# Will this change to a Trainium2 kernel pass its check?

The kernel runs 3 model parts in a row (ditxl, bertb, codegen350) on the 8 cores of one Trainium2 chip. It is written with Tile and Bass and kept as a source tree under src/, which a build step joins into one file. The check builds it, runs it in the instruction-level simulator with the race detector on, and compares the outputs with a reference. The source before the change passes.

## The change

~~~diff
--- a/src/common/attn.py
+++ b/src/common/attn.py
@@ -105,22 +105,22 @@
         maximum(k, a, 1, i)
         t_tile(k, a, 0, i)
         exp(k, a, 0, i)
+        if i == 0 and first:
+            first()
+        if i == 2 and second:
+            second()
         if i:
             pv(k, a, 0, i - 1)
-    if first:
-        first()
+    if third:
+        third()
     row(k, a, 1, 0)
     empty_row(k, a, 1, 0, k.dve)
     pv(k, a, 0, n - 1)
     row(k, a, 1, 1)
     empty_row(k, a, 1, 1, k.dve)
-    if second:
-        second()
     for i in range(n):
         t_tile(k, a, 1, i)
         exp(k, a, 1, i)
-        if i == 1 and third:
-            third()
         if i:
             pv(k, a, 1, i - 1)
         else:
--- a/src/ditxl/heads.py
+++ b/src/ditxl/heads.py
@@ -8,7 +8,7 @@
 def run(k):
     a, s, pe = heads(k), k.s, k.pe
     tile = lambda i: (attn.s_tile(k, a, 0, i), attn.maximum(k, a, 0, i))
-    b0, b1 = a.o_banks
+    bank = a.o_banks[1]
     qkv.tokens(k)
     columns.columns(k, 4)
     qkv.turn(k, 0)
@@ -28,5 +28,8 @@
     attn.row(k, a, 0, 0)
     attn.empty_row(k, a, 0, 0, k.act)
     pe.wait_ge(s.qv_act, 2)
-    attn.second_half(k, a, lambda: mod.second_sums(k, b1), lambda: mod.second_rest(k, b1), lambda: (columns.second_biases(k), mod.second_rows(k, b0)))
+    mod.second_sums(k, bank)
+    attn.second_half(
+        k, a, lambda: mod.second_rest(k, bank), lambda: (columns.second_biases(k), mod.second_rows(k, bank)),
+        lambda: pe.wait_ge(s.md_dve, 9))
 
--- a/src/ditxl/mod.py
+++ b/src/ditxl/mod.py
@@ -82,7 +82,6 @@
     rest(k, k.bank(bank), k.t.d_wm2b, c.M2, c.WM2 + 1, k.t.d_m2, 4)
 def second_rows(k, bank):
     t = k.t
-    k.pe.wait_ge(k.s.at_mix, 2)
     rows(k, k.bank(bank), c.M2, t.d_m2, t.d_m2r, 4, 7)
     exchange.gather(k, t.d_m2a[:], t.d_m2r[:], k.s.x_m2, "R b f -> S b R f")
 def second_total(k, bank):
~~~

## Review

The diff moves the three callbacks of attn.second_half earlier and drops a wait on at_mix in second_rows. What do the helpers of second_half in src/common/attn.py wait on, and which banks do they use?

~~~text
$ cat -n src/common/attn.py | sed -n '1,80p'
1	from src.common.kernel import ACT, ALU, AX
2	class Heads:
3	    def __init__(self, n, e, aug, scale, slots, o_banks, qT, kT, vA, pT, nmax, rec, mix, base):
4	        self.n, self.e, self.aug, self.scale, self.slots, self.o_banks = n, e, aug, scale, slots, o_banks
5	        self.qT, self.kT, self.vA, self.pT, self.nmax, self.rec, self.mix = qT, kT, vA, pT, nmax, rec, mix
6	        self.b = base
7	def slot(k, a, r):
8	    return k.bank(a.slots[r % 3], 2 if a.n > 4 else 1)
9	def spans(a):
10	    return [(x, min(512, 128 * a.n - x)) for x in range(0, 128 * a.n, 512)]
11	def s_tile(k, a, h, i):
12	    s, pe, n, b = k.s, k.pe, a.n, a.b
13	    if h == 0 and i >= 3:
14	        pe.wait_ge(s.at_max, b["max"] + i - 2)
15	    elif h == 1 and i == 0:
16	        pe.wait_ge(s.at_max, b["max"] + n - 1)
17	    elif h == 1 and i == 1:
18	        pe.wait_ge(s.at_row, b["row"] + 1 + (n > 4))
19	    elif h == 1:
20	        pe.wait_ge(s.at_exp, b["exp"] + i - 1)
21	    r = i if h == 0 else n + 1 + 2 * i
22	    ps = slot(k, a, r)
23	    for x, w in spans(a):
24	        last = pe.matmul(ps[:, x : x + w], a.qT[h][:, 128 * i : 128 * i + 128], a.kT[h][:, x : x + w], start=True, stop=True)
25	    last.then_inc(s.at_pe, 1)
26	def maximum(k, a, h, i):
27	    s, dve, n = k.s, k.dve, a.n
28	    r = i if h == 0 else n + 1 + 2 * i
29	    dve.wait_ge(s.at_pe, a.b["pe"] + seen(a, r))
30	    dve.reduce_max(a.nmax[:, h * n + i : h * n + i + 1], slot(k, a, r)[:, : 128 * n], axis=AX.X, negate=True).then_inc(s.at_max, 1)
31	def parts(a):
32	    return (0, 4, a.n) if a.n > 4 else (0, 0, a.n)
33	def row(k, a, h, p):
34	    s, pe, n, b = k.s, k.pe, a.n, a.b
35	    r = n if h == 0 else 3 * n + 1
36	    first, last = parts(a)[p : p + 2]
37	    if p == 0 and h == 0:
38	        pe.wait_ge(s.at_max, b["max"] + n - 2)
39	    elif p == 0:
40	        pe.wait_ge(s.at_exp, b["exp"] + n - 1)
41	    if first == last:
42	        return
43	    pe.wait_ge(s.at_max, b["max"] + n * h + last)
44	    ps = slot(k, a, r)
45	    for i in range(first, last):
46	        mm = pe.matmul(ps[a.aug : a.aug + 1, 128 * i : 128 * i + 128], a.nmax[:, h * n + i : h * n + i + 1], k.t.ident[:], start=True, stop=True)
47	    mm.then_inc(s.at_pe, 1)
48	def empty_row(k, a, h, p, engine):
49	    n = a.n
50	    r = n if h == 0 else 3 * n + 1
51	    first, last = (128 * x for x in parts(a)[p : p + 2])
52	    if first == last:
53	        return
54	    engine.wait_ge(k.s.at_pe, a.b["pe"] + seen(a, r) - 1 + (p == 1))
55	    out, ps = a.qT[h][a.aug : a.aug + 1, first:last], slot(k, a, r)[a.aug : a.aug + 1, first:last]
56	    done = engine.copy(out, ps) if engine is k.act else engine.tensor_copy(out, ps)
57	    done.then_inc(k.s.at_row, 1)
58	def seen(a, r):
59	    more = a.n > 4
60	    return r + 1 + more * ((r >= a.n) + (r >= 3 * a.n + 1))
61	def t_tile(k, a, h, i):
62	    s, pe, n, b = k.s, k.pe, a.n, a.b
63	    if i == 0:
64	        pe.wait_ge(s.at_row, b["row"] + (h + 1) * (1 + (n > 4)))
65	    if h == 0:
66	        pe.wait_ge(s.at_max, b["max"] + n + i)
67	    elif i == 1:
68	        pe.wait_ge(s.at_exp, b["exp"] + n)
69	    elif i >= 3:
70	        pe.wait_ge(s.at_exp, b["exp"] + n + i - 2)
71	    r = n + 2 + 2 * i if h == 0 else 3 * n + 2 + i
72	    ps = slot(k, a, r)
73	    for x, w in spans(a):
74	        last = pe.matmul(ps[:, x : x + w], a.kT[h][:, 128 * i : 128 * i + 128], a.qT[h][:, x : x + w], start=True, stop=True)
75	    last.then_inc(s.at_pe, 1)
76	def exp(k, a, h, i):
77	    s, act, n = k.s, k.act, a.n
78	    r = n + 2 + 2 * i if h == 0 else 3 * n + 2 + i
79	    act.wait_ge(s.at_pe, a.b["pe"] + seen(a, r))
80	    act.activation(a.pT[:, h, i, :], slot(k, a, r)[:, : 128 * n], ACT.Exp, scale=a.scale).then_inc(s.at_exp, 1)
~~~

s_tile and t_tile wait on at_max, at_row and at_exp; row at h=1 and p=0 waits at_exp n-1. The O banks were not among these lines. In the rest of src/common/attn.py, how does pv use a.o_banks, and what increments at_mix?

~~~text
$ cat -n src/common/attn.py | sed -n '81,140p'
81	def pv(k, a, h, i):
82	    s, pe, n = k.s, k.pe, a.n
83	    pe.wait_ge(s.at_exp, a.b["exp"] + h * n + i + 1)
84	    w = a.e + 1
85	    o = k.bank(a.o_banks[h])
86	    for j in range(n):
87	        last = pe.matmul(o[:, w * j : w * j + w], a.pT[:, h, i, 128 * j : 128 * j + 128], a.vA[:, i, h, :w], start=i == 0 and j == 0, stop=i == n - 1, skip_group_check=True)
88	    if i == n - 1:
89	        last.then_inc(s.at_pv, 1)
90	def finish(k, a, h):
91	    s, dve, n, w = k.s, k.dve, a.n, a.e + 1
92	    o = k.bank(a.o_banks[h])[:, : n * w].rearrange("p (j w) -> p j w", w=w)
93	    dve.wait_ge(s.at_pv, a.b["pv"] + h + 1)
94	    if h == 1:
95	        dve.wait_ge(s.at_mix, a.b["mix"] + 2)
96	    dve.reciprocal(a.rec[:], o[:, :, a.e : a.e + 1]).then_inc(s.at_mix, 1)
97	    dve.wait_ge(s.at_mix, a.b["mix"] + 2 * h + 1)
98	    dve.tensor_mul(a.mix[:, :, a.e * h : a.e * h + a.e], o[:, :, : a.e], a.rec[:].to_broadcast([128, n, a.e])).then_inc(s.at_mix, 1)
99	def second_half(k, a, first=None, second=None, third=None):
100	    n = a.n
101	    row(k, a, 0, 1)
102	    empty_row(k, a, 0, 1, k.act)
103	    for i in range(n):
104	        s_tile(k, a, 1, i)
105	        maximum(k, a, 1, i)
106	        t_tile(k, a, 0, i)
107	        exp(k, a, 0, i)
108	        if i:
109	            pv(k, a, 0, i - 1)
110	    if first:
111	        first()
112	    row(k, a, 1, 0)
113	    empty_row(k, a, 1, 0, k.dve)
114	    pv(k, a, 0, n - 1)
115	    row(k, a, 1, 1)
116	    empty_row(k, a, 1, 1, k.dve)
117	    if second:
118	        second()
119	    for i in range(n):
120	        t_tile(k, a, 1, i)
121	        exp(k, a, 1, i)
122	        if i == 1 and third:
123	            third()
124	        if i:
125	            pv(k, a, 1, i - 1)
126	        else:
127	            finish(k, a, 0)
128	    pv(k, a, 1, n - 1)
129	    finish(k, a, 1)
~~~

The slot waits are known and the O banks are still open. The diff also edits src/ditxl/mod.py: what do second_sums, rest and rows write and wait on, and on which engine?

~~~text
$ cat -n src/ditxl/mod.py | sed -n '1,80p'
1	from src.common import exchange
2	from src.common.kernel import ACT, ALU, BF
3	from src.common.setup import IDENT
4	from src.common.stream import RING
5	from src.ditxl import config as c
6	def cond(k, bank):
7	    t, s = k.t, k.s
8	    k.pe.wait_ge(s.su_pool, IDENT)
9	    k.pe.wait_ge(s.rows_m, 32)
10	    ps = k.bank(bank, dt=BF)[:, :2]
11	    k.pe.transpose(ps, t.d_cond[:], t.ident[:2, :2]).then_inc(s.md_pe, 1)
12	    k.dve.wait_ge(s.md_pe, 1)
13	    k.dve.tensor_copy(t.d_cc[:], ps).then_inc(s.md_dve, 1)
14	    k.act.wait_ge(s.md_dve, 1)
15	    k.act.activation(t.d_th[:], t.d_cc[:], ACT.Tanh, scale=0.5).then_inc(s.md_act, 1)
16	    k.dve.wait_ge(s.md_dve, 1)
17	    k.dve.tensor_scalar(t.d_half[:], t.d_cc[:], 0.5, None, ALU.mult).then_inc(s.md_dve, 1)
18	def silu(k):
19	    t, s = k.t, k.s
20	    k.dve.wait_ge(s.md_dve, 2)
21	    k.dve.wait_ge(s.md_act, 1)
22	    k.dve.scalar_tensor_tensor(t.d_silu[:], t.d_th[:], 1.0, t.d_half[:], ALU.add, ALU.mult).then_inc(s.md_dve, 1)
23	def sums(k, ps, w, blocks, load):
24	    t, s, pe = k.t, k.s, k.pe
25	    pe.wait_ge(k.ring[load % RING], 16 * (load // RING + 1))
26	    pe.wait_ge(s.md_dve, 3)
27	    for b in blocks:
28	        pe.matmul(ps[:, b : b + 1], w[:, 128 * b : 128 * b + 128], t.d_silu[:, 0:1], start=b == 0, stop=False, skip_group_check=True)
29	def rest(k, ps, w, n, load, mine, pe_at):
30	    t, s, pe, dve = k.t, k.s, k.pe, k.dve
31	    pe.wait_ge(k.ring[load % RING], 16 * (load // RING + 1))
32	    for b in range(n):
33	        last = pe.matmul(ps[:, b : b + 1], w[:, 128 * b : 128 * b + 128], t.d_silu[:16, 1:2], start=False, stop=True, skip_group_check=True)
34	    last.then_inc(s.md_pe, 1)
35	    dve.wait_ge(s.md_pe, pe_at + 1)
36	    dve.tensor_copy(mine[:], ps[:, :n]).then_inc(s.md_dve, 1)
37	def rows(k, ps, n, mine, out, pe_at, dve_at):
38	    t, s, pe, dve = k.t, k.s, k.pe, k.dve
39	    pe.wait_ge(s.md_dve, dve_at + 1)
40	    pe.wait_ge(s.su_pool, IDENT + 1)
41	    pe.matmul(ps[:n, :128], mine[:], t.ident_f[:], start=True, stop=True).then_inc(s.md_pe, 1)
42	    dve.wait_ge(s.md_pe, pe_at + 2)
43	    dve.tensor_copy(out[:], ps[:n, :128]).then_inc(s.md_dve, 1)
44	    k.pool.wait_ge(s.md_dve, dve_at + 2)
45	def total(k, bank, n, every, sem, dve_at):
46	    t, s, pe = k.t, k.s, k.pe
47	    pe.wait_ge(sem, exchange.RECV)
48	    pe.wait_ge(s.md_dve, dve_at + 2)
49	    for r in range(8):
50	        last = pe.matmul(k.bank(bank)[:, :n], every[:, r, :], t.ident_f[:n, :n], start=r == 0, stop=r == 7)
51	    last.then_inc(s.md_pe, 1)
52	def first(k, bank):
53	    t, ps = k.t, k.bank(bank)
54	    sums(k, ps, t.d_wm1, range(c.M1), c.WM1)
55	    rest(k, ps, t.d_wm1b, c.M1, c.WM1 + 1, t.d_m1, 1)
56	    rows(k, ps, c.M1, t.d_m1, t.d_m1r, 1, 3)
57	    exchange.gather(k, t.d_m1a[:], t.d_m1r[:], k.s.x_m1, "R b f -> S b R f")
58	def first_total(k, bank):
59	    total(k, bank, c.M1, k.t.d_m1a, k.s.x_m1, 3)
60	def first_columns(k, bank):
61	    t, s, dve = k.t, k.s, k.dve
62	    ps = k.bank(bank)
63	    dve.wait_ge(s.md_pe, 4)
64	    dve.wait_ge(s.b1_dve, 1)
65	    dve.tensor_add(t.d_sh1[:], ps[:, 0:9], t.d_b1[:, 0:9]).then_inc(s.md_dve, 1)
66	    dve.tensor_add(t.d_sc1[:], ps[:, 9:18], t.d_b1[:, 9:18]).then_inc(s.md_dve, 1)
67	def apply_first(k):
68	    t, s, dve, act = k.t, k.s, k.dve, k.act
69	    dve.wait_ge(s.md_dve, 7)
70	    dve.wait_ge(s.ln_ev, c.NT)
71	    act.wait_ge(s.md_dve, 7)
72	    act.wait_ge(s.ln_ev, c.NT)
73	    for j in range(c.KC):
74	        sc, sh = t.d_sc1[:, j : j + 1], t.d_sh1[:, j : j + 1]
75	        if j % 3 == 2:
76	            act.activation(t.d_hT[:, j, :], t.d_xT[:, j, :], ACT.Identity, bias=sh, scale=sc).then_inc(s.md_ha, 1)
77	        else:
78	            dve.tensor_scalar(t.d_hT[:, j, :], t.d_xT[:, j, :], sc, sh, ALU.mult, ALU.add).then_inc(s.md_h, 1)
79	def second_sums(k, bank):
80	    sums(k, k.bank(bank), k.t.d_wm2, range(c.M2), c.WM2)
~~~

Lines 85 and 87 put pv(h) on a.o_banks[h], and finish raises at_mix on DVE. In mod.py second_sums waits for a ring load and md_dve 3, rows copies on DVE. Open hazards: b1 shared by d_m2 sums, transposed rows and pv(1); the md_dve 9 count; ring loads or DVE order blocking. What do second_rows, second_total and the rest of mod.py do after line 80?

~~~text
$ cat -n src/ditxl/mod.py | sed -n '81,130p'
81	def second_rest(k, bank):
82	    rest(k, k.bank(bank), k.t.d_wm2b, c.M2, c.WM2 + 1, k.t.d_m2, 4)
83	def second_rows(k, bank):
84	    t = k.t
85	    k.pe.wait_ge(k.s.at_mix, 2)
86	    rows(k, k.bank(bank), c.M2, t.d_m2, t.d_m2r, 4, 7)
87	    exchange.gather(k, t.d_m2a[:], t.d_m2r[:], k.s.x_m2, "R b f -> S b R f")
88	def second_total(k, bank):
89	    t, s, dve = k.t, k.s, k.dve
90	    total(k, bank, c.M2, t.d_m2a, s.x_m2, 7)
91	    b = t.d_cols
92	    dve.wait_ge(s.md_pe, 7)
93	    dve.wait_ge(s.co_dve, 3)
94	    dve.tensor_add(t.d_mod[:].rearrange("p m f -> p (m f)"), k.bank(bank)[:, : c.M2], t.d_bm[:]).then_inc(s.md_dve, 1)
95	    dve.wait_ge(s.md_dve, 10)
96	    dve.tensor_mul(t.d_mbo[:], t.d_mod[:, 0, :], b[:, c.B_O : c.B_O + 9]).then_inc(s.md_dve, 1)
97	    dve.tensor_mul(t.d_mbd[:], t.d_mod[:, 3, :], b[:, c.B_DOWN : c.B_DOWN + 9]).then_inc(s.md_dve, 1)
~~~

The diff's last arguments come from src/ditxl/heads.py. What precedes second_half there, and which offsets and banks does the Heads object carry?

~~~text
$ cat -n src/ditxl/heads.py | sed -n '1,40p'
1	from src.common import attn
2	from src.ditxl import config as c
3	from src.ditxl import columns, mod, qkv
4	def heads(k):
5	    t = k.t
6	    zero = dict(pe=0, max=0, row=0, exp=0, pv=0, mix=0)
7	    return attn.Heads(c.NT, c.E, c.AUG, c.SCALE, (0, 2, 6), (4, 5), (t.d_qT0, t.d_qT1), (t.d_kT0, t.d_kT1), t.d_vA, t.d_pT, t.d_nmax, t.d_rec, t.d_mix, zero)
8	def run(k):
9	    a, s, pe = heads(k), k.s, k.pe
10	    tile = lambda i: (attn.s_tile(k, a, 0, i), attn.maximum(k, a, 0, i))
11	    b0, b1 = a.o_banks
12	    qkv.tokens(k)
13	    columns.columns(k, 4)
14	    qkv.turn(k, 0)
15	    qkv.empty_turn(k, k.act, 0, 0), qkv.empty_turn(k, k.dve, 1, 0)
16	    qkv.turn(k, 1)
17	    qkv.empty_turn(k, k.act, 0, 1), qkv.empty_turn(k, k.act, 1, 1)
18	    pe.wait_ge(s.qt_dve, 1)
19	    tile(0)
20	    pe.wait_ge(s.qt_act, 2)
21	    tile(1)
22	    pe.wait_ge(s.qt_act, 3)
23	    tile(2)
24	    pe.wait_ge(s.co_dve, 1)
25	    qkv.v(k, 0)
26	    tile(3), tile(4), tile(5)
27	    qkv.v(k, 1)
28	    attn.row(k, a, 0, 0)
29	    attn.empty_row(k, a, 0, 0, k.act)
30	    pe.wait_ge(s.qv_act, 2)
31	    attn.second_half(k, a, lambda: mod.second_sums(k, b1), lambda: mod.second_rest(k, b1), lambda: (columns.second_biases(k), mod.second_rows(k, b0)))
~~~

The waits on md_dve, md_pe and at_mix, the ring counts and the callers of second_half decide the hazards named before. Where in src/ do these names occur?

~~~text
$ grep -rnE 'md_dve|md_pe|at_mix|ring\[|second_(half|sums|rest|rows|total|biases)|o_banks|heads\.run|d_wm2|d_m2|WM2' src
src/ditxl/down.py:12:                pe.wait_ge(k.ring[i % RING], 16 * (i // RING + 1))
src/ditxl/stats.py:8:    dve.wait_ge(k.ring[i % RING], 16 * (i // RING + 1))
src/ditxl/config.py:14:X, WM1, WK, WO, WUP, WDN, WM2, XO = (0, 1, 4, 5, 6, 7), 2, 8, 9, 11, 12, 14, 16
src/ditxl/plan.py:14:        ("d_m2", [128, M2], F32, "qkv", "attn"), ("d_m2r", [M2, 128], F32, "qkv", "attn"),
src/ditxl/plan.py:24:    w, _ = run(xt[0][3], ("d_wm2", [128, 128 * M2], BF, "qkv", "attn"), ("d_wm2b", [16, 128 * M2], BF, "qkv", "attn"))
src/ditxl/plan.py:41:    blocks, _ = run(mid, ("d_m1a", [M1, 8, 128], F32, "load", "ln1"), ("d_m2a", [M2, 8, 128], F32, "load", "attn"))
src/ditxl/columns.py:19:def second_biases(k):
src/ditxl/mod.py:11:    k.pe.transpose(ps, t.d_cond[:], t.ident[:2, :2]).then_inc(s.md_pe, 1)
src/ditxl/mod.py:12:    k.dve.wait_ge(s.md_pe, 1)
src/ditxl/mod.py:13:    k.dve.tensor_copy(t.d_cc[:], ps).then_inc(s.md_dve, 1)
src/ditxl/mod.py:14:    k.act.wait_ge(s.md_dve, 1)
src/ditxl/mod.py:16:    k.dve.wait_ge(s.md_dve, 1)
src/ditxl/mod.py:17:    k.dve.tensor_scalar(t.d_half[:], t.d_cc[:], 0.5, None, ALU.mult).then_inc(s.md_dve, 1)
src/ditxl/mod.py:20:    k.dve.wait_ge(s.md_dve, 2)
src/ditxl/mod.py:22:    k.dve.scalar_tensor_tensor(t.d_silu[:], t.d_th[:], 1.0, t.d_half[:], ALU.add, ALU.mult).then_inc(s.md_dve, 1)
src/ditxl/mod.py:25:    pe.wait_ge(k.ring[load % RING], 16 * (load // RING + 1))
src/ditxl/mod.py:26:    pe.wait_ge(s.md_dve, 3)
src/ditxl/mod.py:31:    pe.wait_ge(k.ring[load % RING], 16 * (load // RING + 1))
src/ditxl/mod.py:34:    last.then_inc(s.md_pe, 1)
src/ditxl/mod.py:35:    dve.wait_ge(s.md_pe, pe_at + 1)
src/ditxl/mod.py:36:    dve.tensor_copy(mine[:], ps[:, :n]).then_inc(s.md_dve, 1)
src/ditxl/mod.py:39:    pe.wait_ge(s.md_dve, dve_at + 1)
src/ditxl/mod.py:41:    pe.matmul(ps[:n, :128], mine[:], t.ident_f[:], start=True, stop=True).then_inc(s.md_pe, 1)
src/ditxl/mod.py:42:    dve.wait_ge(s.md_pe, pe_at + 2)
src/ditxl/mod.py:43:    dve.tensor_copy(out[:], ps[:n, :128]).then_inc(s.md_dve, 1)
src/ditxl/mod.py:44:    k.pool.wait_ge(s.md_dve, dve_at + 2)
src/ditxl/mod.py:48:    pe.wait_ge(s.md_dve, dve_at + 2)
src/ditxl/mod.py:51:    last.then_inc(s.md_pe, 1)
src/ditxl/mod.py:63:    dve.wait_ge(s.md_pe, 4)
src/ditxl/mod.py:65:    dve.tensor_add(t.d_sh1[:], ps[:, 0:9], t.d_b1[:, 0:9]).then_inc(s.md_dve, 1)
src/ditxl/mod.py:66:    dve.tensor_add(t.d_sc1[:], ps[:, 9:18], t.d_b1[:, 9:18]).then_inc(s.md_dve, 1)
src/ditxl/mod.py:69:    dve.wait_ge(s.md_dve, 7)
src/ditxl/mod.py:71:    act.wait_ge(s.md_dve, 7)
src/ditxl/mod.py:79:def second_sums(k, bank):
src/ditxl/mod.py:80:    sums(k, k.bank(bank), k.t.d_wm2, range(c.M2), c.WM2)
src/ditxl/mod.py:81:def second_rest(k, bank):
src/ditxl/mod.py:82:    rest(k, k.bank(bank), k.t.d_wm2b, c.M2, c.WM2 + 1, k.t.d_m2, 4)
src/ditxl/mod.py:83:def second_rows(k, bank):
src/ditxl/mod.py:85:    k.pe.wait_ge(k.s.at_mix, 2)
src/ditxl/mod.py:86:    rows(k, k.bank(bank), c.M2, t.d_m2, t.d_m2r, 4, 7)
(87 lines in all)
~~~

In mod.py md_dve reaches 9 at the copy to d_m2r, and o_banks is (4, 5), so the new code puts sums, rest and rows on bank 5. second_biases at columns.py:19 also moves earlier and is unread. What does it read, write and wait on?

~~~text
$ cat -n src/ditxl/columns.py | sed -n '1,45p'
1	from src.common.kernel import ALU, BF
2	from src.ditxl import config as c
3	from src.ditxl.load import ROW_DMAS
4	def first_biases(k, bank):
5	    t, s = k.t, k.s
6	    k.pe.wait_ge(s.rows_1, 16)
7	    ps = k.bank(bank, dt=BF)[:, : c.M1]
8	    k.pe.transpose(ps, t.d_rows1[:], t.ident[: c.M1, : c.M1]).then_inc(s.b1_pe, 1)
9	    k.dve.wait_ge(s.b1_pe, 1)
10	    k.dve.tensor_scalar(t.d_b1[:, 9:18], ps[:, 9:18], 1.0, None, ALU.add)
11	    k.dve.tensor_copy(t.d_b1[:, 0:9], ps[:, 0:9]).then_inc(s.b1_dve, 1)
12	def columns(k, bank):
13	    t, s = k.t, k.s
14	    k.pe.wait_ge(s.rows_d, 16 * ROW_DMAS)
15	    ps = k.bank(bank, dt=BF)[:, : c.ROWS]
16	    k.pe.transpose(ps, t.d_rows[:], t.ident[: c.ROWS, : c.ROWS]).then_inc(s.co_pe, 1)
17	    k.dve.wait_ge(s.co_pe, 1)
18	    k.dve.tensor_copy(t.d_cols[:], ps).then_inc(s.co_dve, 1)
19	def second_biases(k):
20	    t, s = k.t, k.s
21	    k.dve.wait_ge(s.co_dve, 1)
22	    k.dve.tensor_copy(t.d_bm[:], t.d_cols[:, 0:36]).then_inc(s.co_dve, 1)
23	    k.dve.wait_ge(s.co_dve, 2)
24	    k.dve.tensor_scalar(t.d_bm[:, 18:27], t.d_cols[:, 18:27], 1.0, None, ALU.add).then_inc(s.co_dve, 1)
~~~

The md_dve 8 and 9 increments come from rest and rows; where the loads of WM2 are issued and who else calls heads.run and second_total is still open. Which lines of src/ name the ring, the loads, co_dve or the phase calls?

~~~text
$ grep -rnE 'mod\.|heads\.run|heads\(|columns\.|stream\.|RING|c\.WM2|co_dve|co_pe|schedule|\.loads?\(|x_m2' src
src/main.py:5:from src.schedule import program
src/ditxl/down.py:3:from src.common.stream import RING
src/ditxl/down.py:12:                pe.wait_ge(k.ring[i % RING], 16 * (i // RING + 1))
src/ditxl/stats.py:3:from src.common.stream import RING
src/ditxl/stats.py:8:    dve.wait_ge(k.ring[i % RING], 16 * (i // RING + 1))
src/ditxl/columns.py:16:    k.pe.transpose(ps, t.d_rows[:], t.ident[: c.ROWS, : c.ROWS]).then_inc(s.co_pe, 1)
src/ditxl/columns.py:17:    k.dve.wait_ge(s.co_pe, 1)
src/ditxl/columns.py:18:    k.dve.tensor_copy(t.d_cols[:], ps).then_inc(s.co_dve, 1)
src/ditxl/columns.py:21:    k.dve.wait_ge(s.co_dve, 1)
src/ditxl/columns.py:22:    k.dve.tensor_copy(t.d_bm[:], t.d_cols[:, 0:36]).then_inc(s.co_dve, 1)
src/ditxl/columns.py:23:    k.dve.wait_ge(s.co_dve, 2)
src/ditxl/columns.py:24:    k.dve.tensor_scalar(t.d_bm[:, 18:27], t.d_cols[:, 18:27], 1.0, None, ALU.add).then_inc(s.co_dve, 1)
src/ditxl/mod.py:4:from src.common.stream import RING
src/ditxl/mod.py:25:    pe.wait_ge(k.ring[load % RING], 16 * (load // RING + 1))
src/ditxl/mod.py:31:    pe.wait_ge(k.ring[load % RING], 16 * (load // RING + 1))
src/ditxl/mod.py:80:    sums(k, k.bank(bank), k.t.d_wm2, range(c.M2), c.WM2)
src/ditxl/mod.py:82:    rest(k, k.bank(bank), k.t.d_wm2b, c.M2, c.WM2 + 1, k.t.d_m2, 4)
src/ditxl/mod.py:87:    exchange.gather(k, t.d_m2a[:], t.d_m2r[:], k.s.x_m2, "R b f -> S b R f")
src/ditxl/mod.py:90:    total(k, bank, c.M2, t.d_m2a, s.x_m2, 7)
src/ditxl/mod.py:93:    dve.wait_ge(s.co_dve, 3)
src/ditxl/own.py:2:from src.common.stream import RING
src/ditxl/own.py:8:        pe.wait_ge(k.ring[i % RING], 16 * (i // RING + 1))
src/ditxl/up.py:3:from src.common.stream import RING
src/ditxl/up.py:9:        pe.wait_ge(k.ring[c.WUP % RING], 16 * (c.WUP // RING + 1))
src/ditxl/load.py:1:from src.common.stream import RING, issue, issue_by_rank
src/ditxl/load.py:11:    k.act.wait_ge(k.ring[x % RING], 16 * (x // RING + 1))
src/ditxl/load.py:47:    issue(k, c.WM2, [(t.d_wm2[:], wm[0:128, one:]), (t.d_wm2b[:], wm[128:144, one:])])
src/ditxl/qkv.py:2:from src.common.stream import RING
src/ditxl/qkv.py:19:    pe.wait_ge(k.ring[c.WK % RING], 16 * (c.WK // RING + 1))
src/ditxl/qkv.py:60:    engine.wait_ge(s.co_dve, 1)
src/ditxl/heads.py:4:def heads(k):
src/ditxl/heads.py:9:    a, s, pe = heads(k), k.s, k.pe
src/ditxl/heads.py:13:    columns.columns(k, 4)
src/ditxl/heads.py:24:    pe.wait_ge(s.co_dve, 1)
src/ditxl/heads.py:31:    attn.second_half(k, a, lambda: mod.second_sums(k, b1), lambda: mod.second_rest(k, b1), lambda: (columns.second_biases(k), mod.second_rows(k, b0)))
src/ditxl/oproj.py:4:from src.common.stream import RING
src/ditxl/oproj.py:30:            pe.wait_ge(k.ring[i % RING], 16 * (i // RING + 1))
src/schedule.py:17:    mod.silu(k)
src/schedule.py:19:    columns.first_biases(k, 6)
src/schedule.py:20:    mod.first(k, 7)
(67 lines in all)
~~~

columns.py:19-24 uses DVE alone, waits co_dve and writes d_bm without a bank; second_total waits for co_dve 3 before it reads d_bm (mod.py:93-94). schedule.py:17-20 places mod.silu and mod.first. Which bank does second_total get, and what comes before and after heads.run?

~~~text
$ cat -n src/schedule.py | sed -n '1,60p'
1	from concourse import mybir
2	from src.bertb import ff, qkv as bqkv
3	from src.bertb import heads as bheads
4	from src.bertb import oproj as boproj
5	from src.bertb import out as bout
6	from src.codegen350 import ff as cff
7	from src.codegen350 import keys, rot, scores
8	from src.codegen350 import qkv as cqkv
9	from src import stream_order as stream
10	from src.codegen350.load import COUNTS
11	from src.plan import FIRST, LOADED, SCORES, SECOND, SUM
12	from src.common import exchange, setup
13	from src.common.warm import warm
14	from src.ditxl import columns, down, heads, ln1, load, mod, oproj, out, own, qkv, up
15	BF, ACT = mybir.dt.bfloat16, mybir.ActivationFunctionType
16	def first_vectors(k):
17	    mod.silu(k)
18	    load.short_rows(k)
19	    columns.first_biases(k, 6)
20	    mod.first(k, 7)
21	    load.late_rows(k)
22	def start(k):
23	    k.act.preload_act_table_set("exp_and_others")
24	    setup.constants(k)
25	    load.early(k)
26	    qkv.fixed(k)
27	    mod.cond(k, 7)
28	    k.act.preload_act_table_set("natural_log_exp_and_others")
29	    ln1.ln1(k, lambda: first_vectors(k), lambda: mod.first_total(k, 7))
30	    mod.first_columns(k, 7)
31	    mod.apply_first(k)
32	def ditxl(k):
33	    heads.run(k)
34	    oproj.send_mix(k)
35	    mod.second_total(k, 4)
36	    own.own_rows(k, 4)
37	    bqkv.columns(k, 4)
38	    warm(k, 6, 4)
39	    oproj.project(k, 0), oproj.ln2_start(k, 0), oproj.ln2_end(k, 0), oproj.send_h2(k, 0)
40	    oproj.project(k, 1)
41	    up.up(k, 0)
42	    oproj.ln2_start(k, 1)
43	    up.up(k, 1)
44	    oproj.ln2_end(k, 1), oproj.send_h2(k, 1)
45	    k.act.preload_act_table(ACT.Gelu_apprx_tanh)
46	    up.up(k, 2)
47	    bqkv.fixed(k)
48	    down.residual(k, 0)
49	    down.down(k, 0, 0, 6)
50	    down.down(k, 0, 6, 9)
51	    down.total(k, 0, 0), bqkv.hand_over(k, 0)
52	    down.total(k, 0, 1), bqkv.hand_over(k, 1)
53	    for m in range(2):
54	        up.late(k, m, m + 1), up.gelu(k, 1, m, m + 1)
55	    k.act.preload_act_table_set("natural_log_exp_and_others")
56	def bertb(k):
57	    bqkv.products(k), bqkv.empty(k)
58	    bheads.run(k, lambda: (down.total(k, 0, 2), boproj.residual(k)))
59	    boproj.send_mix(k, 8)
60	    up.late(k, 2, 3)
~~~

heads.py:12-27 puts qkv.tokens and qkv.v before second_half; whether they write or still read bank 5 is open, as is what qv_act 2 covers. Which banks and waits does src/ditxl/qkv.py use?

~~~text
$ cat -n src/ditxl/qkv.py | sed -n '1,75p'
1	from src.common.kernel import ACT, ALU
2	from src.common.stream import RING
3	from src.ditxl import config as c
4	TILE_BANK = (6, 7, 0, 1, 2, 3)
5	V_BANK = (4, 5)
6	TURN_BANK = ((6, 0), (2, 6))
7	def fixed(k):
8	    t, s, pool = k.t, k.s, k.pool
9	    todo = [(t.d_vA[:, :, :, c.E : c.E + 1], 1.0)] + [(v[64:128, :], 0.0) for v in (t.d_qT0, t.d_kT0, t.d_qT1, t.d_kT1)]
10	    todo += [(v[c.AUG : c.AUG + 1, :], 1.0) for v in (t.d_kT0, t.d_kT1)]
11	    pool.wait_ge(s.su_pool, 9)
12	    for i, (out, value) in enumerate(todo):
13	        pool.wait_ge(s.su_fix, i)
14	        pool.memset(out, value).then_inc(s.su_fix, 1)
15	FIXED = 7
16	def tokens(k):
17	    t, s, pe = k.t, k.s, k.pe
18	    pe.wait_ge(s.w_q, 16)
19	    pe.wait_ge(k.ring[c.WK % RING], 16 * (c.WK // RING + 1))
20	    for j in range(c.KC):
21	        pe.wait_ge((s.md_h, s.md_h, s.md_ha)[j % 3], (2 * (j // 3) + 1, 2 * (j // 3) + 2, j // 3 + 1)[j % 3])
22	        for n in range(c.NT):
23	            last = pe.matmul(k.bank(TILE_BANK[n])[:, :288], t.d_hT[:, j, 128 * n : 128 * n + 128], t.d_wqkv[:, 0:2, j, :], start=j == 0, stop=j == c.KC - 1)
24	            if j == c.KC - 1:
25	                last.then_inc(s.qk_pe, 1)
26	    for n in range(c.NT):
27	        engine, done = ((k.act, s.qk_act), (k.dve, s.qk_dve))[n % 2]
28	        engine.wait_ge(s.qk_pe, n + 1)
29	        src = k.bank(TILE_BANK[n])[:, :288]
30	        (engine.copy(t.d_qk[:, n, :], src) if engine is k.act else engine.tensor_copy(t.d_qk[:, n, :], src)).then_inc(done, 1)
31	def v(k, u):
32	    t, s, pe, act = k.t, k.s, k.pe, k.act
33	    if u == 0:
34	        pe.wait_ge(s.w_v, 16)
35	    ps = k.bank(V_BANK[u])
36	    for i in range(3):
37	        for j in range(c.KC):
38	            n = 128 * (3 * u + i)
39	            last = pe.matmul(ps[:, 144 * i : 144 * i + 144], t.d_hT[:, j, n : n + 128], t.d_wqkv[:, 2, j, :], start=j == 0, stop=j == c.KC - 1)
40	    last.then_inc(s.qv_pe, 1)
41	    act.wait_ge(s.qv_pe, u + 1)
42	    act.copy(t.d_vA[:, 3 * u : 3 * u + 3, :, : c.E], ps[:, :432].rearrange("p (i h e) -> p i h e", i=3, h=2)).then_inc(s.qv_act, 1)
43	def turn(k, h):
44	    t, s, pe = k.t, k.s, k.pe
45	    pe.wait_ge(s.qk_act, 3)
46	    pe.wait_ge(s.qk_dve, 3)
47	    for i in range(2):
48	        if (h, i) == (1, 1):
49	            pe.wait_ge(s.qt_act, 1)
50	        ps = k.bank(TURN_BANK[h][i], 2)
51	        for n in range(c.NT):
52	            at = 144 * i + c.E * h
53	            last = pe.matmul(ps[: c.E, 128 * n : 128 * n + 128], t.d_qk[:, n, at : at + c.E], t.ident[:], start=True, stop=True)
54	        last.then_inc(s.qt_pe, 1)
55	def empty_turn(k, engine, i, h):
56	    t, s = k.t, k.s
57	    out = ((t.d_qT0, t.d_qT1), (t.d_kT0, t.d_kT1))[i][h][: c.E, :]
58	    at = (c.B_Q, c.B_K)[i] + h
59	    ps, bias = k.bank(TURN_BANK[h][i], 2)[: c.E, : c.T], t.d_cols[: c.E, at : at + 1]
60	    engine.wait_ge(s.co_dve, 1)
61	    engine.wait_ge(s.su_fix, FIXED)
62	    engine.wait_ge(s.qt_pe, 2 * h + i + 1)
63	    if engine is k.act:
64	        engine.activation(out, ps, ACT.Identity, bias=bias).then_inc(s.qt_act, 1)
65	    else:
66	        engine.tensor_scalar(out, ps, bias, None, ALU.add).then_inc(s.qt_dve, 1)
~~~

qkv.py:41-42 closes bank 5: its copy raises qv_act, and PE waits for 2 at heads.py:30. schedule.py:35 gives second_total bank 4, read by finish(0); the dropped at_mix wait stood before it on PE. Does oproj.send_mix, called between, make PE wait for at_mix?

~~~text
$ cat -n src/ditxl/oproj.py | sed -n '1,50p'
1	from src.common import exchange
2	from src.common.kernel import ALU, BF
3	from src.common.norm_t import Norm, affine, center, copies, mean_pe, scaled, variance
4	from src.common.stream import RING
5	from src.ditxl import config as c
6	PE, DVE, ACT = 6, 15, 6
7	TURN = (0, 4)
8	GROUP = ((1, 2, 3), (5, 0, 4))
9	STATS = ((6, 7), (5, 0))
10	def send_mix(k):
11	    t, s = k.t, k.s
12	    k.pool.wait_ge(s.at_mix, 4)
13	    for u, h in enumerate(c.HALVES):
14	        exchange.scatter(k, t.d_mr[:, u], t.d_mix[64 * h : 64 * h + 64], (s.x_mix0, s.x_mix1)[u], "R (S a) j f -> S (a j) R f")
15	def project(k, u):
16	    t, s, pe, dve = k.t, k.s, k.pe, k.dve
17	    mr = t.d_mr[:, u].rearrange("p r f -> p (r f)")
18	    ps = k.bank(TURN[u], dt=BF)[:, : c.KC * c.L].rearrange("p (f l) -> p f l", l=c.L)
19	    pe.wait_ge((s.x_mix0, s.x_mix1)[u], exchange.RECV)
20	    if u == 0:
21	        pe.wait_ge(s.bc_dve, 1)
22	    for f in range(c.KC):
23	        last = pe.transpose(ps[:, f, :], mr[:, 128 * f : 128 * f + 128], t.ident[: c.L, : c.L])
24	    last.then_inc(s.op_pe, 1)
25	    dve.wait_ge(s.op_pe, PE * u + 1)
26	    dve.tensor_tensor(t.d_mT[:, u], ps, t.d_cols[:, c.B_V : c.B_V + 9].unsqueeze(2).to_broadcast([128, c.KC, c.L]), ALU.add).then_inc(s.op_dve, 1)
27	    pe.wait_ge(s.op_dve, DVE * u + 1)
28	    if u == 0:
29	        for i in (c.WO, c.WO + 1):
30	            pe.wait_ge(k.ring[i % RING], 16 * (i // RING + 1))
31	    for g in range(3):
32	        out = k.bank(GROUP[u][g])
33	        for m in range(3):
34	            f = 3 * g + m
35	            for j in range(c.KC):
36	                last = pe.matmul(out[:, c.L * m : c.L * m + c.L], t.d_wo[:, j, 128 * f : 128 * f + 128], t.d_mT[:, u, j, :], start=j == 0, stop=j == c.KC - 1)
37	        last.then_inc(s.op_pe, 1)
38	        dve.wait_ge(s.op_pe, PE * u + 2 + g)
39	        for m in range(3):
40	            f = 3 * g + m
41	            last = dve.scalar_tensor_tensor(t.d_r[:, u, f, :], out[:, c.L * m : c.L * m + c.L], t.d_mod[:, 0, f : f + 1], t.d_xb[:, u, f, :], ALU.mult, ALU.add)
42	        last.then_inc(s.op_dve, 1)
43	def ln2(k, u):
44	    t, s = k.t, k.s
45	    base = {"pe": PE * u + 4, "dve": DVE * u + 1, "act": ACT * u}
46	    return Norm(t.d_r[:, u], t.d_rb[:, u], t.d_c[:, u], t.d_sq[:, u], t.d_rstd[:, u], t.d_t[:, u], t.eps6[:], c.D, STATS[u], (s.op_pe, s.op_dve, s.op_act), base)
47	def ln2_start(k, u):
48	    m = ln2(k, u)
49	    copies(k, m, 3), mean_pe(k, m, 3), center(k, m, 3)
50	def ln2_end(k, u):
~~~

No: oproj.py:12 puts the at_mix wait on pool, so PE gets none there. Before bank 4 is overwritten, total waits on PE for x_m2 at mod.py:47 and md_dve 9 at mod.py:48. Does exchange.gather order its sends, and so x_m2, after anything other than the pool wait for md_dve 9?

~~~text
$ cat -n src/common/exchange.py | sed -n '1,60p'
1	from concourse.replica_groups import CoreAddress, get_dma_mask_from_physical, logical_to_physical_core_id
2	RECV = 16
3	SENT = 16
4	TO0 = 4
5	def gather(k, every, mine, sem, pattern, sent=None):
6	    k.pool.remote_dma_broadcast_einops(every, mine, sem, sent or k.s.sent, repeat=pattern)
7	def scatter(k, every, mine, sem, pattern, sent=None):
8	    k.pool.remote_dma_broadcast_einops(every, mine, sem, sent or k.s.sent, rearrange=pattern)
9	def to_rank0(k, dst_of, src, sem, sent, own):
10	    for arm in k.pool.switch_core_id(n=128):
11	        rank = arm.logical % 8
12	        if rank == 0:
13	            k.pool.dma_start(dst_of(0), src).then_inc(own, 16)
14	            continue
15	        here = logical_to_physical_core_id(arm.logical)
16	        there = logical_to_physical_core_id(arm.logical - rank)
17	        mask, engines = get_dma_mask_from_physical(here, there), 0
18	        for bit in range(16):
19	            if mask >> bit & 1 and bin(engines).count("1") < TO0:
20	                engines |= 1 << bit
21	        peer = CoreAddress.from_physical(there)
22	        k.pool.remote_dma(dst_of(rank), src, sem, sent, peer.pnc, peer.rid, engines)
23	def wait_rank0(engine, sems, sends, sent, own):
24	    for arm in engine.switch_core_id(n=128):
25	        if arm.logical % 8:
26	            engine.wait_ge(sent, sends * TO0)
27	            continue
28	        engine.wait_ge(own, 16 * sends)
29	        for sem in sems:
30	            engine.wait_ge(sem, 7 * TO0)
~~~

exchange.py:5-6 shows one broadcast on pool with no further wait, so x_m2 follows the pool wait for md_dve 9 at mod.py:44, which now precedes finish(0). The hazard on bank 4 is thus open and likely fires. Not read, so left open: ring issue order (load.py, stream.py) and d_bm's neighbours in plan.py. How does the check end?

## Verdict

1. The change runs second_sums before the first loop, second_rest at i=0 and second_biases with second_rows at i=2. Rows move from bank 4 to bank 5, and PE loses its wait for at_mix 2 (mod.py:85).
2. Bank 5 holds. Its V copy raises qv_act, awaited at heads.py:30 before the sums. PE waits for md_dve 8 before rows (mod.py:39) and for md_dve 9 before pv(1).
3. The numbers md_pe 5, 6 and md_dve 8, 9 keep their order. DVE meets each wait after the PE work that it needs in the listed order.
4. Bank 4 loses its guard. finish(0) reads o_banks[0], bank 4, on DVE (attn.py:96, 98). schedule.py:35 then gives bank 4 to second_total, whose PE matmuls overwrite it (mod.py:50). Before, PE had waited for at_mix 2, raised by the last of those reads.
5. Now total waits for x_m2 and md_dve 9 (mod.py:47-48). md_dve 9 comes from the rows copy, which DVE issues before finish(0), and x_m2 from the gather that follows it. exchange.py:5-6 puts no wait in the gather. send_mix waits for at_mix 4 on pool only (oproj.py:12). PE waits after finish(0) in second_half concern at_exp, raised by ACT. Nothing orders PE after the reads.
6. Left open, unread: ring issue order and d_bm placement in plan.py; likely harmless. The bank 4 race weighs most: data race.

Forecast: data race.

## The check

~~~text
tile_stack_ditxl_bertb_codegen350.py: 43 modules, 1851 lines
E   concourse.bass_interp.WorkerRaceCondition: Worker process crashed during simulation: 1 (exit code 1), 3 (exit code 1), 5 (exit code 1), 6 (exit code 1), 7 (exit code 1)
E   Worker 1 raised bass_rust.PsumBankConflict: PSUM bank conflict (core 0): PE WRITE(banks) and the earlier DVE READ(banks) both use PSUM bank 4, partitions 0-31, and nothing orders them: the earlier instruction is DVE instruction #70 and engine PE is only synchronized with DVE instructions through #68. Two engines may not access one 2048-byte PSUM bank within the same 32-partition quadrant at the same time, reads included and whether or not their bytes overlap (here partitions 0-127 on DVE and 0-127 on PE): the bank is one single-ported RAM per partition and the hardware does not arbitrate. On trn2 the NEFF runs to completion and NRT reports TRAINIUM_NC_ERROR_TYPE_PSUM_COLLISION (NRT_EXEC_COMPLETED_WITH_ERR, code 1004), a colliding read can return corrupted data and a colliding Activation or DVE write is mostly dropped; measured for every pairing of a PE write, an Activation read or write and a DVE read or write in one block, clean across quadrants and across banks. Order the two with a semaphore wait, or put them on different banks. (neuron-cc's scheduler fences such pairs, in a p
E   Prior Instruction I-2250 : DVE TensorTensor wait:S[at_mix]>=1 out=[dt.bfloat16@timed_kernel/d_mix_180_set:[[864, 128], [144, 6], [1, 72]]] in=[dt.float32@banks_set+2048:[[4096, 128], [73, 6], [1, 72]], dt.float32@timed_kernel/d_rec_122_set:[[6, 128], [1, 6], [0, 72]]] op=AluOpType.mult  update:S[at_mix]++1 layer=timed_kernel
E   Current Instruction I-2327 :  PE Matmult wait:S[md_dve]>=9 out=[dt.float32@banks_set+2048:[[4096, 128], [1, 36]]] in=[dt.float32@timed_kernel/ident_f_96_set:[[128, 36], [1, 36]], dt.float32@timed_kernel/d_m2a_191_set:[[1024, 36], [1, 128]]] start_tensor_calc=True stop_tensor_calc=False tile_size=(64, 128) tile_position=(0, 0)  layer=timed_kernel
E   Prior READ AP: PhysicalAccessPattern(ap=[[4096, 128], [73, 6], [1, 72]], offset=2048, dtype=dt.float32, dynamic_ap_info=None, memref='banks', memsetref='banks_set', shape_register=None, bass_ap=None)
E   Current WRITE AP: PhysicalAccessPattern(ap=[[4096, 128], [1, 36]], offset=2048, dtype=dt.float32, dynamic_ap_info=None, memref='banks', memsetref='banks_set', shape_register=None, bass_ap=None)
E   Prior Instruction Traceback:
E     File "test_sim_stack_ditxl_bertb_codegen350.py", line 1161, in test_tile_stack_ditxl_bertb_codegen350
E       _rtest()
E     File "test_sim_stack_ditxl_bertb_codegen350.py", line 867, in test_tile_stack_ditxl_bertb_codegen350
E       _ret = tile_stack_ditxl_bertb_codegen350_kernel(tc, ins, outs)
E     File "src/main.py:27, in tile_stack_ditxl_bertb_codegen350_kernel
E       schedule__program(k)
E     File "src/schedule.py:152, in schedule__program
E       schedule__ditxl(k)
E     File "src/schedule.py:33, in schedule__ditxl
E       ditxl_heads__run(k)
E     File "src/ditxl/heads.py:32, in ditxl_heads__run
E       common_attn__second_half(
E     File "src/common/attn.py:127, in common_attn__second_half
E       common_attn__finish(k, a, 0)
E     File "src/common/attn.py:98, in common_attn__finish
E       dve.tensor_mul(a.mix[:, :, a.e * h : a.e * h + a.e], o[:, :, : a.e], a.rec[:].to_broadcast([128, n, a.e])).then_inc(s.at_mix, 1)
E   Current Instruction Traceback:
E     File "test_sim_stack_ditxl_bertb_codegen350.py", line 1161, in test_tile_stack_ditxl_bertb_codegen350
E       _rtest()
E     File "test_sim_stack_ditxl_bertb_codegen350.py", line 867, in test_tile_stack_ditxl_bertb_codegen350
E       _ret = tile_stack_ditxl_bertb_codegen350_kernel(tc, ins, outs)
E     File "src/main.py:27, in tile_stack_ditxl_bertb_codegen350_kernel
E       schedule__program(k)
E     File "src/schedule.py:152, in schedule__program
E       schedule__ditxl(k)
E     File "src/schedule.py:35, in schedule__ditxl
E       ditxl_mod__second_total(k, 4)
E     File "src/ditxl/mod.py:89, in ditxl_mod__second_total
E       ditxl_mod__total(k, bank, ditxl_config__M2, t.d_m2a, s.x_m2, 7)
E     File "src/ditxl/mod.py:50, in ditxl_mod__total
E       last = pe.matmul(k.bank(bank)[:, :n], every[:, r, :], t.ident_f[:n, :n], start=r == 0, stop=r == 7)
E   (The other workers' errors are in this exception's `raised`, and on stderr.)
1 failed
~~~

## Finding the cause

The message names DVE's TensorTensor of attn.py:98 reading bank 4 and PE's matmul of mod.py:50 writing it, with md_dve 9 as PE's wait. A likely cure is a PE wait for at_mix 2 in second_total. Which lines of src/ increment, wait for or clear at_mix, so that 2 stays unambiguous there?

~~~text
$ grep -rnE 'at_mix|sem_clear|clear\(|def wait_ge' src
src/ditxl/oproj.py:12:    k.pool.wait_ge(s.at_mix, 4)
src/schedule.py:63:    k.pe.wait_ge(k.s.at_mix, 8)
src/common/attn.py:95:        dve.wait_ge(s.at_mix, a.b["mix"] + 2)
src/common/attn.py:96:    dve.reciprocal(a.rec[:], o[:, :, a.e : a.e + 1]).then_inc(s.at_mix, 1)
src/common/attn.py:97:    dve.wait_ge(s.at_mix, a.b["mix"] + 2 * h + 1)
src/common/attn.py:98:    dve.tensor_mul(a.mix[:, :, a.e * h : a.e * h + a.e], o[:, :, : a.e], a.rec[:].to_broadcast([128, n, a.e])).then_inc(s.at_mix, 1)
src/common/sems.py:14:NAMES = ["su_pool", "su_fix", "enda", "got0", "end1", "got1", "end", "end2", "late_q", "late_u", "late_f", "late_v", "sent", "sent_h2", "sent_ff", "sent0", "own0", "sent1", "own1", "sent2", "own2", "at_pe", "at_max", "at_row", "at_exp", "at_pv", "at_mix", *DITXL, *BERTB, *CODEGEN350, *STREAM]
src/bertb/oproj.py:12:def send_mix(k, at_mix):
src/bertb/oproj.py:13:    k.pool.wait_ge(k.s.at_mix, at_mix)
~~~

The listing shows at_mix incremented in finish on DVE (attn.py:96, 98) and no clear by the searched names, so a PE wait for 2 means that the last bank 4 read of finish(0) is done. Does this wait in second_total order the matmul of total after it?

The message names a PSUM bank conflict on bank 4: the tensor_mul of finish(0) on DVE (attn.py:98) reads it, and the first matmul of total on PE (mod.py:50), called by second_total(k, 4) at schedule.py:35, overwrites it. PE waits there for x_m2 and md_dve 9 (mod.py:47-48). The change moves second_rows into the first loop of second_half, so DVE raises md_dve to 9 before it reaches finish(0). It also removes PE's wait for at_mix 2 in second_rows, which had ordered PE after both bank 4 reads (attn.py:96 and 98). send_mix waits for at_mix on pool, not on PE. The removed wait belongs before total, now the next PE write to bank 4 after pv(0).

~~~diff
--- a/src/ditxl/mod.py
+++ b/src/ditxl/mod.py
@@ -86,6 +86,8 @@
     exchange.gather(k, t.d_m2a[:], t.d_m2r[:], k.s.x_m2, "R b f -> S b R f")
 def second_total(k, bank):
     t, s, dve = k.t, k.s, k.dve
+    s_pe = k.pe
+    s_pe.wait_ge(s.at_mix, 2)
     total(k, bank, c.M2, t.d_m2a, s.x_m2, 7)
     b = t.d_cols
     dve.wait_ge(s.md_pe, 7)
~~~

The bank 4 conflict should disappear, since PE now waits for the second at_mix increment, which comes with the last bank 4 read. The gather still starts early. No other hazard was found, so the check likely passes; ring order and d_bm's placement in plan.py remain unread.

~~~text
tile_stack_ditxl_bertb_codegen350.py: 43 modules, 1853 lines
Relative error of output 0 in the simulator: 2.491e-03
Relative error of output 1 in the simulator: 5.698e-03
Relative error of output 2 in the simulator: 7.306e-03
1 passed
~~~

## Why

The change moved second_rows ahead of finish(0) and removed its PE wait for at_mix 2 in src/ditxl/mod.py. DVE then raised md_dve to 9 before the tensor_mul of finish(0) in src/common/attn.py read PSUM bank 4. In second_total, PE waited for x_m2 and md_dve 9, neither of which followed that read. The check reported a PsumBankConflict between it and PE's matmul in total. With a PE wait for at_mix 2 in second_total, the check passed. No run isolates the move from the removed wait.

In these runs, the bank 4 matmuls of second_total passed where a PE wait for at_mix 2 stood ahead of them, in second_rows or in second_total, and failed where md_dve 9 came before finish(0) without that wait.

Read before the verdict: src/common/attn.py:1-80, src/common/attn.py:81-140, src/ditxl/mod.py:1-80, src/ditxl/mod.py:81-130, src/ditxl/heads.py:1-40, src/ditxl/columns.py:1-45, src/schedule.py:1-60, src/ditxl/qkv.py:1-75, src/ditxl/oproj.py:1-50, src/common/exchange.py:1-60.
